# Will this change to a Trainium2 kernel pass its check?

The kernel runs 3 model parts in a row (switch, bloom560, glmedge) on the 8 cores of one Trainium2 chip. It is written with Tile and Bass and kept as a source tree under src/, which a build step joins into one file. The check builds it, runs it in the instruction-level simulator with the race detector on, and compares the outputs with a reference. The source before the change passes.

## The change

~~~diff
--- a/src/bloom/attend.py
+++ b/src/bloom/attend.py
@@ -2,7 +2,7 @@
 from src.common.exchange import Link
 from src.common.kinds import P
 from src.common.linear import evacuate
-ORDER = (1, 3, 2, 7, 6, 5, 4, 0)
+ORDER = (3, 2, 1, 7, 6, 5, 4, 0)
 def open_swap(env, b):
     b["mix_in"] = env.sb("bl_mix_in")
     b["swap"] = Link(env, [b["mix_in"][:]])
--- a/src/bloom/output.py
+++ b/src/bloom/output.py
@@ -4,8 +4,9 @@
 from src.common.order import rows_of
 PARTS = {"odd": (1, slice(0, HALF), slice(0, 1024))} | {n: (0, slice(HALF, P), cols) for n, cols in enumerate(COLS)}
 def clear(env, g):
-    g["y"] = env.sb("gl_y")
-    env.nc.gpsimd.memset(g["y"][:], 0.0)
+    g["y"], g["sum"] = [env.sb(f"gl_y{h}") for h in range(2)], []
+    for y in g["y"]:
+        env.nc.gpsimd.memset(y[:], 0.0)
 def home(env, b, name):
     parity, part, cols = PARTS[name]
     rows, of_rank = rows_of(b["y1_all"][:, :], parity)
@@ -17,18 +18,15 @@
     finish(env, b, False, COLS[0])
     b["link"].run(home(env, b, 0))
     store(env, b, "odd")
-def rest(env, b, marks):
-    sums(env, b, False, COLS[1])()
-    b["link"].run(swap(b, False, COLS[1]))
+def rest(env, b, beside, sends):
+    use = sums(env, b, False, COLS[1])
+    beside()
+    use()
+    b["link"].run(swap(b, False, COLS[1]), *sends())
     store(env, b, 0)
     finish(env, b, False, COLS[1])
     b["link"].run(home(env, b, 1))
-    for mark in marks:
-        mark()
-def last(env, b, g):
-    b["link"].run(b["link"].to_root(g["y"][:, :, :], [(lambda rank: g["y"][:, rank, :], g["sum"][:])]), b["link"].settle(
-        [b["pair"][:, 0].rearrange("p k t -> p (k t)"), b["theirs"][:], b["y1"][:], g["part"][:, :, :, :], g["sum"][:]]))
-    env.nc.sync.dma_start(out=env.outs[2][:, :].rearrange("t (r n) -> t r n", r=8), in_=g["y"][:, :, :])
-    store(env, b, 1)
-    b["link"].close()
+def settle(env, b, g):
+    return b["link"].settle([b["pair"][:, 0].rearrange("p k t -> p (k t)"), b["theirs"][:], b["y1"][:], g["part"][:, :, :, :],
+                             *(x[:] for x in g["sum"])])
 
--- a/src/bloom/project.py
+++ b/src/bloom/project.py
@@ -8,7 +8,7 @@
     b["pair"], b["from"], b["y1_all"] = env.sb("bl_pair"), env.sb("bl_from"), env.nc.dram_tensor("y1_all", [TOKENS, D], BF16)
     g["all"], g["parts"] = env.sb("gl_all"), env.sb("gl_parts")
     b["link"] = Link(env, [b["pair"][:, 1].rearrange("p k t -> p (k t)"), b["from"][:], g["all"][:], g["parts"][:, :, :, :],
-                           b["y1_all"][:, :], g["y"][:, :, :]], 13, tied=False, own=True)
+                           b["y1_all"][:, :], *(y[:, :, :] for y in g["y"])], 14, tied=False, own=True)
 def project_out(env, b):
     nc = env.nc
     x2, row = env.sb("bl_x2"), RowStats(env)
--- a/src/bloom/qkv.py
+++ b/src/bloom/qkv.py
@@ -26,8 +26,7 @@
 class Projections:
     def __init__(self, env, b):
         self.env, self.nc, self.b = env, env.nc, b
-        self.ps = {("k", 1): env.ps("wide", [P, 1024], F32)[:, 0:512], ("q", 1): env.ps("low", [P, 512], F32)[:]}
-        self.ps |= {(name, 0): env.ps("half", [P, 512], F32)[:] for name in "qk"}
+        self.ps = {(name, n): env.ps("low" if n else "half", [P, 512], F32)[:] for n in range(2) for name in "qk"}
         self.vs = [env.ps("mid", [P, 4, P], F32) for _ in range(2)]
     def rows(self, name, part, n):
         for k in range(*PARTS[part]):
@@ -55,18 +54,24 @@
         for n in range(2):
             for name in "qk":
                 p.rows(name, part, n)
-            p.values(part, n)
+        p.values(part, 0)
     p.rows("q", last, 0)
     p.rows("k", last, 0)
     p.copy_q(0, 0, "dve")
     p.copy_k(0)
     p.copy_q(0, 1, "dve")
-    p.rows("k", last, 1)
-    p.copy_k(1)
-    p.rows("q", last, 1)
-    def turn(n):
+    def values(n):
+        if n:
+            for part in range(last):
+                p.values(part, n)
         p.values(last, n)
         evacuate(env, b["v"][n][:], p.vs[n][:], "act")
-        p.copy_q(1, n, "act")
-    return [lambda: turn(0), lambda: turn(1)]
+    def keys():
+        p.rows("k", last, 1)
+        p.copy_k(1)
+    def queries():
+        p.rows("q", last, 1)
+        for head in range(2):
+            p.copy_q(1, head, "act")
+    return [lambda: values(0), lambda: (values(1), keys()), queries]
 
--- a/src/common/attention.py
+++ b/src/common/attention.py
@@ -30,7 +30,7 @@
             return
         unit = self.units[i][1]
         ps = self.s_ps[i] = self.env.ps("wide", [P, 1024], F32)
-        if unit.width < 640:
+        if unit.width < 640 and i > len(self.units) // 2:
             self.nc.tensor.matmul(ps[:, 0:256], lhsT=self.env.consts.ident[:], rhs=self.env.consts.warm[:, 0:256],
                                   start=True, stop=True)
         for n in range(0, unit.width, 512):
--- a/src/common/exchange.py
+++ b/src/common/exchange.py
@@ -1,7 +1,7 @@
 from concourse.bass import Dst, RemoteDMATransfer, Src
 from src.common.kinds import GROUPS
 from src.common.routes import ARMS, CROSSING, ENGINE_PAIRS, FAN_ENGINES, arms, engines_between, rank_of, reach
-RING = 15
+RING = 16
 class Link:
     def __init__(self, env, buffers, count=1, stream=None, tied=True, own=False):
         self.env = env
--- a/src/glm/down.py
+++ b/src/glm/down.py
@@ -1,22 +1,23 @@
 from src.common.kinds import F32, P
 from src.common.linear import evacuate
-from src.glm.config import KF, OUT
+from src.glm.config import HALF_D, KF, OUT
 from src.glm.hidden import flip
 def down(env, g, half_done):
-    nc = env.nc
-    g["part"], g["hid_t"] = env.sb("gl_part"), [env.sb(f"gl_hid_t{n}") for n in range(2)]
-    flip(env, g, 0)
-    for n in range(4):
-        h, cores = n // 2, slice(n % 2 * 4, n % 2 * 4 + 4)
-        ps = env.ps("low" if n % 2 else "mid", [P, 4, OUT // 2], F32)
-        for k in range(KF):
-            if n == 0 and k == KF // 2:
-                flip(env, g, 1)
+    g["part"] = env.sb("gl_part")
+    def products(ps, h, n, ks):
+        for k in ks:
             w = env.w["gl_down"][:, k, :] if k < 4 else env.w["gl_down_late"][:, k - 4, :]
-            nc.tensor.matmul(ps[:], lhsT=g["hid_t"][k // 3][:, k % 3, :],
-                             rhs=w.rearrange("p (s h c) -> p s h c", s=8, h=2)[:, cores, h, :], start=k == 0,
-                             stop=k == KF - 1)
-        evacuate(env, g["part"][:, h, cores, :], ps[:], "act" if n % 2 else "dve")
-        if n == 1:
-            half_done()
+            at = h * HALF_D + n * (HALF_D // 2)
+            env.nc.tensor.matmul(ps[:].rearrange("p s c -> p (s c)"), lhsT=g["hid_t"][k // 3][:, k % 3, :],
+                                 rhs=w[:, at:at + HALF_D // 2], start=k == 0, stop=k == KF - 1)
+    for h in range(2):
+        ps = [env.ps(bank, [P, 4, OUT // 2], F32) for bank in ("mid", "low")]
+        for ks in (range(3), range(3, KF)) if h == 0 else (range(KF),):
+            for n in range(2):
+                products(ps[n], h, n, ks)
+                if h == n == 0 and ks.start == 0:
+                    flip(env, g, 1)
+        for n, on in enumerate(("dve", "act")):
+            evacuate(env, g["part"][:, h, n * 4:n * 4 + 4, :], ps[n][:], on)
+        half_done(h)
 
--- a/src/glm/hidden.py
+++ b/src/glm/hidden.py
@@ -13,15 +13,18 @@
     for n in range(2):
         for name in ("gate", "up"):
             product(name, n, range(4))
-    hid = g["hid"] = env.sb("gl_hid")
+    hid, g["hid_t"] = env.sb("gl_hid"), [env.sb(f"gl_hid_t{n}") for n in range(2)]
+    g["hid"] = hid
     for n in range(2):
-        for name in ("gate", "up"):
-            product(name, n, range(4, 8))
+        product("gate", n, range(4, 8))
+        if n:
+            flip(env, g, 0)
+        product("up", n, range(4, 8))
         act, part = env.sb("gl_act"), slice(n * HALF, (n + 1) * HALF)
         nc.scalar.activation(out=act[:], in_=ps["gate", n][:], func=ACT.Silu, scale=g["scale"][:])
         nc.vector.scalar_tensor_tensor(out=hid[:, part], in0=ps["up", n][:], scalar=g["scale"][:], in1=act[:],
                                        op0=ALU.mult, op1=ALU.mult)
 def flip(env, g, n):
     flipped = transpose_blocks(env, "wide", g["hid"][:, n * HALF:(n + 1) * HALF], KF // 2)
-    evacuate(env, g["hid_t"][n][:], flipped[:], "dve" if n else "act")
+    evacuate(env, g["hid_t"][n][:], flipped[:], "dve")
 
--- a/src/glm/output.py
+++ b/src/glm/output.py
@@ -1,15 +1,18 @@
 import concourse.bass as bass
 from src.common.kinds import ALU, F32, P
 from src.common.linear import accumulate
-from src.glm.config import OUT
+from src.glm.config import HALF_D, OUT
 def spread(env, b, g, h):
     part = g["part"][:, h, :, :].rearrange("p s c -> p (s c)")
     return b["link"].broadcast(g["parts"][:, h, :, :], part, "rearrange", "R p (S n) -> S p R n")
-def total(env, g):
-    ps = env.ps("low", [P, 2, OUT // 2], F32)
-    for h in range(2):
-        accumulate(env, ps[:, h, :], ((env.consts.ident[:], g["parts"][:, h, r, :]) for r in range(8)))
-    g["sum"] = env.sb("gl_sum")
-    env.nc.vector.tensor_tensor(out=g["sum"][:], in0=ps[:].rearrange("p h c -> p (h c)"),
-                                in1=g["all"][:, bass.ds((env.pid & 3) * OUT, OUT)], op=ALU.add)
+def total(env, g, h):
+    ps, out = env.ps("mid" if h else "low", [P, OUT // 2], F32), env.sb(f"gl_sum{h}")
+    accumulate(env, ps[:], ((env.consts.ident[:], g["parts"][:, h, r, :]) for r in range(8)))
+    env.nc.vector.tensor_tensor(out=out[:], in0=ps[:], in1=g["all"][:, bass.ds(env.pid * (OUT // 2), OUT // 2)], op=ALU.add)
+    g["sum"].append(out)
+def home(env, b, g, h):
+    y = g["y"][h]
+    return b["link"].to_root(y[:, :, :], [(lambda rank: y[:, rank, :], g["sum"][h][:])])
+def store(env, g, h):
+    env.nc.sync.dma_start(out=env.outs[2][:, h * HALF_D:(h + 1) * HALF_D], in_=g["y"][h][:].rearrange("p r c -> p (r c)"))
 
--- a/src/glm/plan.py
+++ b/src/glm/plan.py
@@ -13,10 +13,10 @@
     *(Slot(f"gl_ht{half}", (4, 128), "gl.hidden", "gl.hidden") for half in range(2)),
     Slot("gl_act", (FC // 2,), "gl.hidden", "gl.hidden", "f32", bufs=2),
     Slot("gl_hid", (FC,), "gl.hidden", "gl.down"),
-    *(Slot(f"gl_hid_t{n}", (KF // 2, 128), "gl.down", "gl.down") for n in range(2)),
+    *(Slot(f"gl_hid_t{n}", (KF // 2, 128), "gl.hidden", "gl.down") for n in range(2)),
     Slot("gl_part", (2, 8, OUT // 2), "gl.down", "gl.out"),
     Slot("gl_parts", (2, 8, OUT // 2), "bl.proj", "gl.out"),
-    Slot("gl_sum", (OUT,), "gl.out", "gl.out"),
-    Slot("gl_y", (8, OUT), "bl.attn", "gl.out"),
+    *(Slot(f"gl_sum{h}", (OUT // 2,), "bl.last", "gl.out") for h in range(2)),
+    *(Slot(f"gl_y{h}", (8, OUT // 2), "bl.attn", "gl.out") for h in range(2)),
 ]
 
--- a/src/schedule.py
+++ b/src/schedule.py
@@ -134,11 +134,18 @@
     bl_output.even_half(env, b)
     env.enter("gl.down")
     marks = []
-    gl_down.down(env, g, lambda: marks.append(gl_output.spread(env, b, g, 0)))
-    marks.append(gl_output.spread(env, b, g, 1))
+    gl_down.down(env, g, lambda h: marks.append(gl_output.spread(env, b, g, h)))
     env.enter("bl.last")
-    bl_output.rest(env, b, marks)
+    def first_total():
+        marks[0]()
+        gl_output.total(env, g, 0)
+    bl_output.rest(env, b, first_total, lambda: [gl_output.home(env, b, g, 0)])
+    gl_output.store(env, g, 0)
     env.enter("gl.out")
-    gl_output.total(env, g)
-    bl_output.last(env, b, g)
+    marks[1]()
+    gl_output.total(env, g, 1)
+    b["link"].run(gl_output.home(env, b, g, 1), bl_output.settle(env, b, g))
+    gl_output.store(env, g, 1)
+    bl_output.store(env, b, 1)
+    b["link"].close()
 
~~~

## Review

The first question is which files src/ holds, so that the exchange, the plans and the slot allocator can be found.

~~~text
$ wc -l src/*
    1 src/NAME
   40 src/bloom/attend.py
   12 src/bloom/config.py
   76 src/bloom/inputs.py
   80 src/bloom/mlp.py
   53 src/bloom/norm.py
   33 src/bloom/output.py
   44 src/bloom/plan.py
   31 src/bloom/project.py
   71 src/bloom/qkv.py
  206 src/build.py
   64 src/common/arena.py
  125 src/common/attention.py
   50 src/common/consts.py
   40 src/common/env.py
   77 src/common/exchange.py
   15 src/common/kinds.py
   41 src/common/linear.py
   17 src/common/norms.py
   10 src/common/order.py
   74 src/common/pipe.py
   31 src/common/plan.py
   16 src/common/routes.py
   48 src/common/stream.py
   12 src/common/transpose.py
   29 src/common/vectors.py
    9 src/glm/config.py
   21 src/glm/down.py
    9 src/glm/fold.py
   26 src/glm/hidden.py
    8 src/glm/inputs.py
   14 src/glm/output.py
   21 src/glm/plan.py
   17 src/glm/prep.py
   15 src/main.py
  143 src/schedule.py
   46 src/switch/attend.py
   29 src/switch/combine.py
   15 src/switch/config.py
   73 src/switch/experts.py
   55 src/switch/inputs.py
   57 src/switch/plan.py
   22 src/switch/project.py
   83 src/switch/qkv.py
   53 src/switch/route.py
 2012 total
~~~

The listing shows 45 files, with src/common/exchange.py at 77 lines. The next question is how Link hands out semaphores, and what count and own mean.

~~~text
$ cat -n src/common/exchange.py | sed -n '1,77p'
1	from concourse.bass import Dst, RemoteDMATransfer, Src
2	from src.common.kinds import GROUPS
3	from src.common.routes import ARMS, CROSSING, ENGINE_PAIRS, FAN_ENGINES, arms, engines_between, rank_of, reach
4	RING = 15
5	class Link:
6	    def __init__(self, env, buffers, count=1, stream=None, tied=True, own=False):
7	        self.env = env
8	        self.guard = env.tc.collective(replica_groups=GROUPS, shared_outs=buffers, sems=count + own, stream=stream,
9	                                       alternate_barrier_sems=not tied)
10	        self.cc = self.guard.__enter__()
11	        self.sems = list(self.cc.sems)
12	        self.own, self.sent = self.sems.pop() if own else None, [0] * ARMS
13	    def close(self):
14	        self.guard.__exit__(None, None, None)
15	    def take(self, count=1):
16	        taken, self.sems = self.sems[:count], self.sems[count:]
17	        assert len(taken) == count, "open the link with more semaphores"
18	        return taken
19	    def broadcast(self, dst, src, kind, pattern):
20	        (sem,) = self.take()
21	        count = self.cc.remote_dma_broadcast_einops(dst, src, remote_sem=sem, local_sem=self.own, **{kind: pattern})
22	        if self.own:
23	            self.sent = [n + self.env.nc.gpsimd.remote_dma_broadcast_local_sem_inc for n in self.sent]
24	        return lambda: self.cc.wait_inc(sem, count, acquire=[dst])
25	    def run(self, *steps):
26	        for arm in arms(self.env):
27	            for send, _ in steps:
28	                send(arm)
29	        for _, mark in steps:
30	            mark()
31	    def send(self, arm, dst, src, sem, rank):
32	        core, mask = reach(arm, rank)
33	        self.cc.remote_dma(dst, src, remote_sem=sem, pid=core.pnc, routing_id=core.rid, dma_engine_mask=mask,
34	                           local_sem=self.own)
35	        self.sent[arm.logical] += mask.bit_count()
36	    def to_peer(self, dst, src, whole=None):
37	        (sem,) = self.take()
38	        def send(arm):
39	            to, of = (x(rank_of(arm)) if callable(x) else x for x in (dst, src))
40	            self.send(arm, to, of, sem, rank_of(arm) ^ 1)
41	        return send, lambda: self.cc.wait_inc(sem, 16, acquire=[dst if whole is None else whole])
42	    def to_all(self, dst, src, senders):
43	        (sem,) = self.take()
44	        rows = src.shape[0]
45	        def send(arm):
46	            if rank_of(arm) in senders:
47	                first = senders.index(rank_of(arm)) * rows
48	                self.cc.remote_dma_fused(fan_out(arm, sem, dst[first:first + rows], src), local_sem=self.own)
49	                self.sent[arm.logical] += 16
50	        return send, lambda: self.cc.wait_inc(sem, len(senders) * FAN_ENGINES, acquire=[dst])
51	    def to_root(self, every, pieces):
52	        (sem,) = self.take()
53	        def send(arm):
54	            for slot, mine in pieces:
55	                self.send(arm, slot(rank_of(arm)), mine, sem, 0)
56	            if not rank_of(arm):
57	                self.cc.wait_inc(sem, len(pieces) * sum(engines_between(r, 0) for r in range(8)), acquire=[every])
58	        return send, lambda: None
59	    def settle(self, sources):
60	        def wait(arm):
61	            self.cc.wait_inc(self.own, self.sent[arm.logical], acquire_for_writing=sources, block_collective=True)
62	            self.sent[arm.logical] = 0
63	        return wait, lambda: None
64	def root_stores(env, stores):
65	    for arm in arms(env):
66	        if not rank_of(arm):
67	            for out, src in stores:
68	                env.nc.gpsimd.dma_start(out=out, in_=src)
69	def fan_out(arm, recv, slot, src):
70	    near, far = ([pair for pair in ENGINE_PAIRS if bool(pair & CROSSING) == crosses] for crosses in (False, True))
71	    sends = []
72	    for to in range(8):
73	        core, _ = reach(arm, to)
74	        mask = (near if to // 4 == rank_of(arm) // 4 else far).pop()
75	        sends.append(RemoteDMATransfer(srcs=[Src(src)], dma_engine_mask=mask,
76	                                       dsts=[Dst(slot, rid=core.rid, pnc=core.pnc, write_sem=recv.sem)]))
77	    return sends
~~~

The exchange.py lines show that take() asserts on too few semaphores and that settle waits on the own semaphore with a count tracked per arm. The listing shows src/schedule.py with 143 lines. The question is in which order the phases run.

~~~text
$ cat -n src/schedule.py | sed -n '64,143p'
64	    bl_inputs.load_slope(env, b)
65	    env.w.small_loads()
66	    env.consts.orders()
67	    env.enter("sw.attn")
68	    t["v"] = env.sb("sw_v")
69	    v = sw_qkv.values(env, t)
70	    sw_attend.attend(env, t, [lambda: (rest_of_q(), v[0]()), *v[1:]])
71	    sw_attend.swap(env, t)
72	    env.enter("sw.proj")
73	    sw_inputs.share_b(env, t)
74	    busiest.rounds()
75	    env.w.open("sw.proj", keep_warm(env, 5, "low"))
76	    spread(env, t["gm"], t["gm_row"], ("act", "act"))
77	    sw_route.load_most(env, t)
78	    sw_route.setup(env, t)
79	    keep_warm(env, 4)
80	    sw_project.project_out(env, t)
81	    sw_combine.first_tokens(env, t)
82	    sw_project.scale(env, t)
83	    bl_inputs.load_rows(env, b)
84	    env.vec.turn(LATE, late, "v_late")
85	    keep_warm(env, 10)
86	    sw_combine.more_rounds(env, t)
87	    keep_warm(env, 4)
88	    here = env.arrived(t["in"])
89	    env.w.open("experts", here)
90	    bl_inputs.load_folded(env, b, here)
91	    bl_inputs.load_wo(env, b)
92	    env.w.open("experts, late", here)
93	    sw_combine.first_round(env, t, lambda: bl_inputs.alibi(env, b))
94	    env.enter("sw.combine")
95	    bl_qkv.open_share(env, t, b)
96	    bl_inputs.fold_bias(env, b)
97	    env.w.open("gather", keep_warm(env, 2, "wide"))
98	    sw_combine.output(env, t, bl_norm.watch_first(env, t))
99	def bloom(env):
100	    t, b = env.t, env.b
101	    env.enter("bl.norm")
102	    bl_norm.first_norm(env, t, b)
103	    bl_qkv.share(env, b)
104	    bl_inputs.spread_rows(env, b)
105	    bl_inputs.fold_weights(env, b)
106	    bl_qkv.clear_queries(env, b)
107	    bl_qkv.also(env, b, lambda link: sw_combine.home(env, t, link))
108	    keep_warm(env, 14)
109	    env.enter("bl.qkv")
110	    rest_of_v = bl_qkv.project(env, b)
111	    bl_norm.residual(env, t, b)
112	    env.enter("bl.attn")
113	    bl_attend.open_swap(env, b)
114	    bl_output.clear(env, env.g)
115	    bl_attend.attend(env, b, rest_of_v)
116	    bl_attend.swap(env, b)
117	    env.enter("bl.proj")
118	    bl_project.open_link(env, b, env.g)
119	    env.w.open("bl.proj", keep_warm(env, 8))
120	    bl_project.project_out(env, b)
121	    env.enter("bl.hot")
122	    bl_mlp.odd_tokens(env, b)
123	    env.enter("bl.cold")
124	    b["use"] = bl_mlp.even_tokens(env, b)
125	def glm(env):
126	    b, g = env.b, env.g
127	    env.enter("gl.hidden")
128	    gl_prep.turn(env, g)
129	    b["use"]()
130	    b["link"].run(bl_mlp.swap(b, False, bl_mlp.COLS[0]), bl_output.home(env, b, "odd"))
131	    sw_combine.store(env, env.t)
132	    gl_prep.scales(env, g)
133	    gl_hidden.hidden(env, g)
134	    bl_output.even_half(env, b)
135	    env.enter("gl.down")
136	    marks = []
137	    gl_down.down(env, g, lambda: marks.append(gl_output.spread(env, b, g, 0)))
138	    marks.append(gl_output.spread(env, b, g, 1))
139	    env.enter("bl.last")
140	    bl_output.rest(env, b, marks)
141	    env.enter("gl.out")
142	    gl_output.total(env, g)
143	    bl_output.last(env, b, g)
~~~

The question for src/bloom/qkv.py is in which order the banks and engines are used, both before the attention phase and in the two turns that the change makes three.

~~~text
$ cat -n src/bloom/qkv.py | sed -n '1,71p'
1	from src.bloom.config import KQ, NEW, TOKENS
2	from src.common.exchange import Link
3	from src.common.kinds import BF16, F32, P
4	from src.common.linear import evacuate
5	PARTS = ((0, 3), (3, 6))
6	def open_share(env, t, b):
7	    b["hall"] = [env.sb(f"bl_hall{part}") for part in range(len(PARTS))]
8	    t["y0_all"] = env.nc.dram_tensor("y0_all", [TOKENS, NEW], BF16)
9	    b["share"] = Link(env, [*(tile[:].rearrange("p r k t -> p r (k t)") for tile in b["hall"]), t["y0_all"][:, :],
10	                            b["wo"][1][:, :, :].rearrange("p c d -> p (c d)")], len(PARTS) + 2, stream="bloom")
11	def share(env, b):
12	    for mark in [b["share"].broadcast(tile[:].rearrange("p r k t -> p r (k t)"),
13	                                      b["ht"][:, first:last, :].rearrange("p k t -> p (k t)"), "repeat", "R p x -> S p R x")
14	                 for tile, (first, last) in zip(b["hall"], PARTS)]:
15	        mark()
16	def also(env, b, home):
17	    mine, theirs = (wo[:, :, :].rearrange("p c d -> p (c d)") for wo in b["wo"])
18	    b["share"].run(home(b["share"]), b["share"].to_peer(theirs, mine))
19	    b["share"].close()
20	    env.w.open("bl.qkv", env.note())
21	def clear_queries(env, b):
22	    b["q"] = [[env.sb(f"bl_q{head}{n}") for n in range(2)] for head in range(2)]
23	    for n in range(2):
24	        for head in range(2):
25	            env.nc.gpsimd.memset(b["q"][head][n][64 - head * 64:128 - head * 64, :], 0.0)
26	class Projections:
27	    def __init__(self, env, b):
28	        self.env, self.nc, self.b = env, env.nc, b
29	        self.ps = {("k", 1): env.ps("wide", [P, 1024], F32)[:, 0:512], ("q", 1): env.ps("low", [P, 512], F32)[:]}
30	        self.ps |= {(name, 0): env.ps("half", [P, 512], F32)[:] for name in "qk"}
31	        self.vs = [env.ps("mid", [P, 4, P], F32) for _ in range(2)]
32	    def rows(self, name, part, n):
33	        for k in range(*PARTS[part]):
34	            mm = self.nc.tensor.matmul(
35	                self.ps[name, n].rearrange("p (r t) -> p r t", r=4), lhsT=self.b["w" + name][:, k, :],
36	                rhs=self.b["hall"][part][:, n * 4:(n + 1) * 4, k - PARTS[part][0], :], start=k == 0, stop=k == KQ - 1)
37	        return mm
38	    def values(self, part, n):
39	        for i in range(4):
40	            for k in range(*PARTS[part]):
41	                self.nc.tensor.matmul(
42	                    self.vs[n][:, i, :], lhsT=self.b["hall"][part][:, 4 * n + i, k - PARTS[part][0], :],
43	                    rhs=self.b["wv"][:, k, :], start=k == i == 0, stop=k == KQ - 1 and i == 3, skip_group_check=True)
44	    def copy_q(self, n, head, on):
45	        mine = slice(head * 64, head * 64 + 64)
46	        evacuate(self.env, self.b["q"][head][n][mine, :], self.ps["q", n][mine, :], on, scale=0.125,
47	                 bias=self.b["b_q"][mine, :])
48	    def copy_k(self, n):
49	        evacuate(self.env, self.b["k"][n][:], self.ps["k", n], "act", bias=self.b["b_k"][:])
50	def project(env, b):
51	    for name in "kv":
52	        b[name] = [env.sb(f"bl_{name}{n}") for n in range(2)]
53	    p, last = Projections(env, b), len(PARTS) - 1
54	    for part in range(last):
55	        for n in range(2):
56	            for name in "qk":
57	                p.rows(name, part, n)
58	            p.values(part, n)
59	    p.rows("q", last, 0)
60	    p.rows("k", last, 0)
61	    p.copy_q(0, 0, "dve")
62	    p.copy_k(0)
63	    p.copy_q(0, 1, "dve")
64	    p.rows("k", last, 1)
65	    p.copy_k(1)
66	    p.rows("q", last, 1)
67	    def turn(n):
68	        p.values(last, n)
69	        evacuate(env, b["v"][n][:], p.vs[n][:], "act")
70	        p.copy_q(1, n, "act")
71	    return [lambda: turn(0), lambda: turn(1)]
~~~

The question for src/common/attention.py is where the attention loop takes the wide banks.

~~~text
$ cat -n src/common/attention.py | sed -n '1,80p'
1	from dataclasses import dataclass
2	from typing import Any, Callable
3	from src.common.kinds import ACT, ALU, BF16, F32, P, bcast
4	HEAD = 64
5	@dataclass
6	class Unit:
7	    q: Any
8	    k: Callable
9	    v: Callable
10	    bias: Any
11	    width: int
12	    place: int = 0
13	    copy: str = "turns"
14	class Group:
15	    def __init__(self, size, finish: dict, bank="low"):
16	        self.size, self.finish, self.bank, self.ps, self.count = size, finish, bank, None, 0
17	class Step:
18	    def __init__(self, units, flip: Callable, group: Group, bank="low"):
19	        self.units, self.flip, self.group, self.bank = units, flip, group, bank
20	        self.out = self.total = self.inv = None
21	class Pipeline:
22	    def __init__(self, env, layer, steps):
23	        self.env, self.nc, self.layer, self.steps = env, env.nc, layer, steps
24	        self.units = [(step, unit) for step in steps for unit in step.units]
25	        self.s_ps, self.p, self.t_ps, self.pt = {}, {}, {}, {}
26	    def sb(self, name):
27	        return self.env.sb(f"{self.layer}_at_{name}")
28	    def scores(self, i):
29	        if i == len(self.units):
30	            return
31	        unit = self.units[i][1]
32	        ps = self.s_ps[i] = self.env.ps("wide", [P, 1024], F32)
33	        if unit.width < 640:
34	            self.nc.tensor.matmul(ps[:, 0:256], lhsT=self.env.consts.ident[:], rhs=self.env.consts.warm[:, 0:256],
35	                                  start=True, stop=True)
36	        for n in range(0, unit.width, 512):
37	            w = min(512, unit.width - n)
38	            mm = self.nc.tensor.matmul(ps[:, n:n + w], lhsT=unit.q, rhs=unit.k(n // 512, w), start=True, stop=True)
39	            if i == n == 0:
40	                self.env.w.open(f"{self.layer}.attn", mm)
41	    def softmax(self, i):
42	        step, unit = self.units[i]
43	        w, s, top = unit.width, self.sb("s"), self.sb("top")
44	        self.nc.vector.tensor_tensor_reduce(out=s[:, :w], in0=self.s_ps.pop(i)[:, :w], in1=unit.bias, scale=-1.0,
45	                                            scalar=3.0e38, op0=ALU.add, op1=ALU.min, accum_out=top[:])
46	        if step.total is None:
47	            step.total = self.sb("sum")
48	        p = self.p[i] = self.sb("p")
49	        self.nc.scalar.activation(out=p[:, :w], in_=s[:, :w], func=ACT.Exp, bias=top[:], scale=-1.0,
50	                                  accum_out=step.total[:, unit.place:unit.place + 1])
51	    def tiles(self, i):
52	        unit = self.units[i][1]
53	        tiles = unit.width // P
54	        return tiles, tiles if tiles < 4 or unit.copy == "dve" else (tiles + 1) // 2
55	    def flip(self, i):
56	        p, apart, (tiles, cut) = self.p.pop(i), self.units[i][1].copy == "apart", self.tiles(i)
57	        for on in ("act", "dve"):
58	            if on == "act" or apart:
59	                ps = self.env.ps("mid", [P, 8, P], BF16)
60	            self.t_ps[i, on] = ps
61	        for j in (*range(cut, tiles), *range(cut)) if apart else range(tiles):
62	            self.nc.tensor.transpose(self.t_ps[i, "dve" if j < cut else "act"][:, j, :], p[:, j * P:(j + 1) * P],
63	                                     self.env.consts.ident[:])
64	    def copy(self, i, on):
65	        (tiles, cut), ps = self.tiles(i), self.t_ps[i, on]
66	        if on == "dve":
67	            pt = self.pt[i, on] = self.sb("ptd" if cut <= 4 else "pt")
68	            self.nc.vector.tensor_copy(out=pt[:, :cut, :], in_=ps[:, :cut, :])
69	        elif cut < tiles:
70	            pt = self.pt[i, on] = self.sb("pta")
71	            self.nc.scalar.copy(out=pt[:, :tiles - cut, :], in_=ps[:, cut:tiles, :])
72	    def values(self, i):
73	        step, unit = self.units[i]
74	        if step.out is None:
75	            step.out = self.env.ps(step.bank, [P, len(step.units), HEAD], F32)
76	        tiles, cut = self.tiles(i)
77	        for j in range(tiles):
78	            pt = self.pt[i, "dve"][:, j, :] if j < cut else self.pt[i, "act"][:, j - cut, :]
79	            self.nc.tensor.matmul(step.out[:, unit.place, :], lhsT=pt, rhs=unit.v(j), start=j == 0, stop=j == tiles - 1)
80	    def last_of_step(self, i):
~~~

The question for src/bloom/attend.py is how ORDER maps to units, and when a unit first needs keys, queries or values of the second half.

~~~text
$ cat -n src/bloom/attend.py | sed -n '1,40p'
1	from src.common.attention import Group, Pipeline, Step, Unit
2	from src.common.exchange import Link
3	from src.common.kinds import P
4	from src.common.linear import evacuate
5	ORDER = (1, 3, 2, 7, 6, 5, 4, 0)
6	def open_swap(env, b):
7	    b["mix_in"] = env.sb("bl_mix_in")
8	    b["swap"] = Link(env, [b["mix_in"][:]])
9	def attend(env, b, extra):
10	    nc = env.nc
11	    mix_t = b["mix_t"] = env.sb("bl_mix_t")
12	    groups = (ORDER[0:4], ORDER[4:7], ORDER[7:8])
13	    def group_of(i):
14	        return next(n for n, tiles in enumerate(groups) if i in tiles)
15	    def flip(i):
16	        place = sorted(groups[group_of(i)]).index(i)
17	        def end(bank, mix, first, last):
18	            nc.tensor.matmul(bank[:, place, :], lhsT=mix[:], rhs=env.consts.placed[:], start=first, stop=last,
19	                             skip_group_check=True)
20	        return end
21	    def finish(n, first, last, on):
22	        at = sorted(groups[n]).index(first)
23	        return lambda bank: evacuate(env, mix_t[:, first:last + 1, :], bank[:, at:at + last - first + 1, :], on,
24	                                     bias=b["b_v"][:])
25	    def unit(i, head):
26	        part, first, width = slice(head * 64, head * 64 + 64), 896 - i * P, (i + 1) * P
27	        return Unit(b["q"][head][i // 4][:, i % 4 * P:(i % 4 + 1) * P], lambda n, w: b["k"][n][:, 0:w],
28	                    lambda j: b["v"][j // 4][:, j % 4, part], b["bias"][:, head, first:first + width], width, head,
29	                    "dve" if i in ORDER[6:] else "turns")
30	    made = [Group(4, {"a": finish(0, 1, 3, "dve"), "b": finish(0, 7, 7, "act")}), Group(3, {"a": finish(1, 4, 6, "act")}),
31	            Group(1, {"a": finish(2, 0, 0, "dve")})]
32	    steps = [Step([unit(i, 0), unit(i, 1)], flip(i), made[group_of(i)], "wide" if i in ORDER[6:] else "low") for i in ORDER]
33	    Pipeline(env, "bl", steps).run(extra, 14, [
34	        ("scores", 15), ("softmax", 14), ("softmax", 15), ("values", 11), ("flip", 13), ("copy", 12, "dve"), ("scale", 11),
35	        ("values", 12), ("invert", 13), ("copy", 13, "dve"), ("flip", 14), ("flip", 15), ("values", 13), ("end", 11),
36	        ("copy", 14, "dve"), ("copy", 15, "dve"), ("invert", 15), ("values", 14), ("values", 15), ("scale", 13), ("end", 13),
37	        ("finish", 13), ("scale", 15), ("end", 15), ("finish", 15)])
38	def swap(env, b):
39	    b["swap"].broadcast(b["mix_in"][:], b["mix_t"][:], "rearrange", "R p S t -> S p R t")()
40	    b["swap"].close()
~~~

Hazards so far: low banks held by q1 and k1 while attention steps take low, 14 link semaphores plus own, RING at 16, new slots in memory, and late keys. The question is when the three extra turns run relative to the first low and mid allocations in attention.

~~~text
$ cat -n src/common/attention.py | sed -n '80,125p'
80	    def last_of_step(self, i):
81	        return 0 <= i < len(self.units) and self.units[i][0].units[-1] is self.units[i][1]
82	    def invert(self, i):
83	        if self.last_of_step(i):
84	            step, n = self.units[i][0], len(self.units[i][0].units)
85	            step.inv = self.sb("inv")
86	            self.nc.vector.reciprocal(out=step.inv[:, :n], in_=step.total[:, :n])
87	    def scale(self, i):
88	        if self.last_of_step(i):
89	            step, n = self.units[i][0], len(self.units[i][0].units)
90	            step.mix = self.sb("mix")
91	            self.nc.vector.tensor_tensor(out=step.mix[:, :n * HEAD].rearrange("p (n c) -> p n c", n=n), in0=step.out[:],
92	                                         in1=bcast(step.inv[:, :n], HEAD), op=ALU.mult)
93	    def end(self, i):
94	        if self.last_of_step(i):
95	            step, group = self.units[i][0], self.units[i][0].group
96	            if group.ps is None:
97	                group.ps = self.env.ps(group.bank, [P, group.size, P], F32)
98	            group.count += 1
99	            step.flip(group.ps, step.mix, group.count == 1, group.count == group.size)
100	            return group if group.count == group.size else None
101	    def finish(self, i, *names):
102	        group = self.units[i][0].group
103	        for name in names or group.finish:
104	            group.finish[name](group.ps)
105	    def run(self, extra, turns, tail):
106	        self.scores(0)
107	        for i in range(turns):
108	            self.scores(i + 1)
109	            self.softmax(i)
110	            if i < len(extra):
111	                extra[i]()
112	            self.invert(i - 2)
113	            if i >= 3:
114	                self.values(i - 3)
115	            if i >= 1:
116	                self.flip(i - 1)
117	            self.scale(i - 3)
118	            if i >= 1:
119	                self.copy(i - 1, "act")
120	            if i >= 2:
121	                self.copy(i - 2, "dve")
122	            if self.end(i - 4) and i + 1 < turns:
123	                self.finish(i - 4)
124	        for what, *args in tail:
125	            getattr(self, what)(*args)
~~~

The question for src/common/arena.py is how slots get their offsets and what keeps two live slots apart.

~~~text
$ cat -n src/common/arena.py | sed -n '1,64p'
1	from dataclasses import dataclass
2	from math import prod
3	from concourse import mybir
4	from src.common.kinds import BF16, F32, P
5	SBUF_BYTES = 212_863 // 32 * 32
6	SIZE = {"bf16": 2, "f32": 4, "i32": 4}
7	BANKS = {"wide": (0, 2, 2), "half": (2, 1, 2), "mid": (4, 1, 2), "low": (6, 1, 2), "lows": (6, 2, 1)}
8	BANK_BYTES = 2048
9	@dataclass
10	class Slot:
11	    name: str
12	    shape: tuple
13	    first: str
14	    last: str
15	    dtype: str = "bf16"
16	    bufs: int = 1
17	    parts: int = P
18	    @property
19	    def bytes(self):
20	        return -(-prod(self.shape) * SIZE[self.dtype] // 32) * 32
21	def place(slots, order):
22	    at = {stage: i for i, stage in enumerate(order)}
23	    spans = {s.name: (at[s.first], at[s.last]) for s in slots}
24	    assert len(spans) == len(slots), "two slots have one name"
25	    placed, offsets = [], {}
26	    for s in sorted(slots, key=lambda s: (spans[s.name][0] - spans[s.name][1], -s.bytes * s.bufs)):
27	        a, b = spans[s.name]
28	        taken = sorted((o, o + n) for o, n, c, d in placed if c <= b and a <= d)
29	        off = 0
30	        for lo, hi in taken:
31	            if off + s.bytes * s.bufs <= lo:
32	                break
33	            off = max(off, hi)
34	        assert off + s.bytes * s.bufs <= SBUF_BYTES, f"{s.name}: {off} + {s.bytes * s.bufs} bytes do not fit"
35	        placed.append((off, s.bytes * s.bufs, a, b))
36	        offsets[s.name] = off
37	    return offsets
38	class Arena:
39	    def __init__(self, env, slots, order):
40	        self.slots = {s.name: s for s in slots}
41	        self.offsets = place(slots, order)
42	        self.types = {"bf16": BF16, "f32": F32, "i32": mybir.dt.int32}
43	        self.pool = env.stack.enter_context(env.tc.tile_pool(name="arena", bufs=1))
44	        self.banks = env.stack.enter_context(env.tc.psum_pool(name="banks", bufs=1))
45	        self.order, self.now, self.count = list(order), 0, 0
46	    def enter(self, stage):
47	        self.now += 1
48	        assert self.order[self.now - 1] == stage, f"stage {stage} is out of order"
49	    def sbuf(self, name):
50	        s = self.slots[name]
51	        now = self.order[self.now - 1]
52	        live = self.order[self.order.index(s.first):self.order.index(s.last) + 1]
53	        assert now in live, f"{name} lives in {live}, not in {now}"
54	        self.count += 1
55	        return self.pool.tile(
56	            [s.parts, *s.shape], self.types[s.dtype], name=f"{name}_{self.count}", tag=name, bufs=s.bufs,
57	            offset=self.offsets[name])
58	    def psum(self, name, shape, dtype):
59	        first, banks, bufs = BANKS[name]
60	        self.count += 1
61	        assert prod(shape[1:]) * (4 if dtype == F32 else 2) <= banks * BANK_BYTES
62	        return self.banks.tile(
63	            shape, dtype, name=f"{name}_{self.count}", tag=name, bufs=bufs, offset=first * BANK_BYTES,
64	            padded_shape=[P, banks * BANK_BYTES // (4 if dtype == F32 else 2)] if len(shape) == 2 else None)
~~~

In attention.py lines 105 to 123 the first low tile of attention is taken by values at turn 3, after extra[1] at turn 1 and extra[2] at turn 2 have released the low tiles. The arena shows half at banks 2 and 3, inside wide. The question for src/glm/hidden.py is which banks gate and up hold when the moved flip(0) asks for a wide tile.

~~~text
$ cat -n src/glm/hidden.py | sed -n '1,26p'
1	from src.common.kinds import ACT, ALU, F32, P
2	from src.common.linear import evacuate
3	from src.common.transpose import transpose_blocks
4	from src.glm.config import FC, KF, KH
5	HALF = FC // 2
6	def hidden(env, g):
7	    nc = env.nc
8	    ps = {(name, n): env.ps("low" if n else "mid", [P, HALF], F32) for n in range(2) for name in ("gate", "up")}
9	    def product(name, n, ks):
10	        for k in ks:
11	            nc.tensor.matmul(ps[name, n][:], lhsT=g["ht"][k // 4][:, k % 4, :],
12	                             rhs=env.w["gl_" + name][:, k, n * HALF:(n + 1) * HALF], start=k == 0, stop=k == KH - 1)
13	    for n in range(2):
14	        for name in ("gate", "up"):
15	            product(name, n, range(4))
16	    hid = g["hid"] = env.sb("gl_hid")
17	    for n in range(2):
18	        for name in ("gate", "up"):
19	            product(name, n, range(4, 8))
20	        act, part = env.sb("gl_act"), slice(n * HALF, (n + 1) * HALF)
21	        nc.scalar.activation(out=act[:], in_=ps["gate", n][:], func=ACT.Silu, scale=g["scale"][:])
22	        nc.vector.scalar_tensor_tensor(out=hid[:, part], in0=ps["up", n][:], scalar=g["scale"][:], in1=act[:],
23	                                       op0=ALU.mult, op1=ALU.mult)
24	def flip(env, g, n):
25	    flipped = transpose_blocks(env, "wide", g["hid"][:, n * HALF:(n + 1) * HALF], KF // 2)
26	    evacuate(env, g["hid_t"][n][:], flipped[:], "dve" if n else "act")
~~~

Low holds gate and up of n = 1 in hidden while wide is free. The byte placement of the glm and bloom stages is still open, because gl_hid_t and gl_sum now start in an earlier stage and gl_sum and gl_y are each split in two. The question is which Slots src/bloom/plan.py lists, with their stages.

~~~text
$ cat -n src/bloom/plan.py | sed -n '1,44p'
1	from src.bloom.config import D, FH, KD, KF, KQ, SPAN
2	from src.common.arena import Slot
3	BL_SLOTS = [
4	    Slot("bl_wq", (KQ, 128), "sw.proj", "bl.qkv"),
5	    Slot("bl_wk", (KQ, 128), "sw.proj", "bl.qkv"),
6	    Slot("bl_wv", (KQ, 128), "sw.proj", "bl.attn"),
7	    Slot("bl_tail", (3, KQ, 128), "sw.norm", "bl.norm"),
8	    Slot("bl_ga", (2, KQ), "sw.norm", "bl.norm"),
9	    Slot("bl_ba", (2, KQ), "sw.norm", "sw.combine"),
10	    Slot("bl_wo0", (4, D), "sw.proj", "bl.proj"),
11	    Slot("bl_wo1", (4, D), "sw.proj", "bl.proj"),
12	    Slot("bl_up", (KD, FH), "sw.proj", "bl.cold"),
13	    Slot("bl_down", (KF, D), "bl.norm", "bl.last"),
14	    Slot("bl_fold", (KQ, 128), "bl.norm", "bl.norm", "f32", bufs=2),
15	    Slot("bl_ga32", (2, KQ), "bl.norm", "bl.norm", "f32"),
16	    Slot("bl_bq", (1,), "sw.combine", "bl.attn", "f32"),
17	    Slot("bl_bk", (1,), "sw.combine", "bl.attn", "f32"),
18	    Slot("bl_bv", (1,), "sw.combine", "bl.attn", "f32"),
19	    Slot("bl_slope_raw", (2,), "sw.qkv", "bl.attn"),
20	    Slot("bl_slope", (2,), "sw.proj", "bl.attn", "f32"),
21	    Slot("bl_gap_raw", (SPAN,), "sw.proj", "sw.proj", "i32"),
22	    Slot("bl_bias", (2, SPAN), "sw.proj", "bl.attn", "f32"),
23	    Slot("bl_rows", (2, D), "sw.proj", "bl.norm", parts=1),
24	    Slot("bl_bo", (D,), "bl.norm", "bl.proj"),
25	    Slot("bl_bdown", (D,), "bl.norm", "bl.proj"),
26	    Slot("bl_x", (D,), "bl.qkv", "bl.proj", "f32"),
27	    Slot("bl_stats", (4, 6), "sw.combine", "bl.proj", "f32"),
28	    Slot("bl_agg", (2,), "sw.combine", "bl.proj", "f32"),
29	    Slot("bl_rstd", (1,), "sw.combine", "bl.proj", "f32"),
30	    Slot("bl_xh", (D,), "bl.norm", "bl.proj"),
31	    Slot("bl_ht", (KQ, 128), "bl.norm", "bl.qkv"),
32	    *(Slot(f"bl_hall{part}", (8, KQ // 2, 128), "sw.proj", "bl.attn") for part in range(2)),
33	    *(Slot(f"bl_q{head}{n}", (512,), "bl.norm", "bl.attn") for head in range(2) for n in range(2)),
34	    *(Slot(f"bl_k{n}", (512,), "bl.qkv", "bl.attn") for n in range(2)),
35	    *(Slot(f"bl_v{n}", (4, 128), "bl.qkv", "bl.attn") for n in range(2)),
36	    Slot("bl_mix_t", (8, 128), "bl.attn", "bl.proj"),
37	    Slot("bl_mix_in", (8, 128), "bl.attn", "bl.proj"),
38	    Slot("bl_x2", (D,), "bl.proj", "gl.out", "f32"),
39	    Slot("bl_pair", (2, KD, 128), "bl.proj", "bl.cold"),
40	    Slot("bl_hid", (KF, 256), "bl.hot", "bl.last"),
41	    Slot("bl_theirs", (D,), "bl.hot", "gl.out"),
42	    Slot("bl_from", (D,), "bl.proj", "gl.out"),
43	    Slot("bl_y1", (D,), "bl.hot", "gl.out"),
44	]
~~~

The plan gives bl_wq and bl_wk the last stage bl.qkv, while the change moves the last products of half 1, which read them, into turns 1 and 2 of bl.attn. This is a new hazard. The question for src/glm/plan.py is which slots, apart from gl_y, begin in bl.attn and could lie on those bytes.

~~~text
$ cat -n src/glm/plan.py | sed -n '1,21p'
1	from src.common.arena import Slot
2	from src.glm.config import D, FC, HALF_D, KD, KF, OUT
3	GL_SLOTS = [
4	    Slot("gl_gate", (KD, FC), "bl.norm", "gl.hidden"),
5	    Slot("gl_up", (KD, FC), "bl.proj", "gl.hidden"),
6	    Slot("gl_down", (4, D), "bl.hot", "gl.down"),
7	    Slot("gl_down_late", (KF - 4, D), "bl.cold", "gl.down"),
8	    Slot("gl_fold", (FC,), "bl.hot", "bl.cold", bufs=4),
9	    Slot("gl_all", (HALF_D,), "bl.proj", "gl.out"),
10	    Slot("gl_scale", (1,), "gl.hidden", "gl.hidden", "f32"),
11	    Slot("gl_sums", (2,), "gl.hidden", "gl.hidden", "f32"),
12	    Slot("gl_sq", (HALF_D // 2,), "gl.hidden", "gl.hidden", bufs=2),
13	    *(Slot(f"gl_ht{half}", (4, 128), "gl.hidden", "gl.hidden") for half in range(2)),
14	    Slot("gl_act", (FC // 2,), "gl.hidden", "gl.hidden", "f32", bufs=2),
15	    Slot("gl_hid", (FC,), "gl.hidden", "gl.down"),
16	    *(Slot(f"gl_hid_t{n}", (KF // 2, 128), "gl.down", "gl.down") for n in range(2)),
17	    Slot("gl_part", (2, 8, OUT // 2), "gl.down", "gl.out"),
18	    Slot("gl_parts", (2, 8, OUT // 2), "bl.proj", "gl.out"),
19	    Slot("gl_sum", (OUT,), "gl.out", "gl.out"),
20	    Slot("gl_y", (8, OUT), "bl.attn", "gl.out"),
21	]
~~~

The question for src/schedule.py is the order of the stages and of the slot lists handed to place(), which decide the offsets of bl_wq and bl_wk.

~~~text
$ cat -n src/schedule.py | sed -n '1,63p'
1	from src.bloom import attend as bl_attend
2	from src.bloom import inputs as bl_inputs
3	from src.bloom import mlp as bl_mlp
4	from src.bloom import norm as bl_norm
5	from src.bloom import output as bl_output
6	from src.bloom import project as bl_project
7	from src.bloom import qkv as bl_qkv
8	from src.bloom.plan import BL_SLOTS
9	from src.common.env import Env
10	from src.common.linear import keep_warm, spread
11	from src.common.plan import COMMON_SLOTS, attention_slots
12	from src.common.vectors import LATE
13	from src.glm import down as gl_down
14	from src.glm import hidden as gl_hidden
15	from src.glm import inputs as gl_inputs
16	from src.glm import output as gl_output
17	from src.glm import prep as gl_prep
18	from src.glm.plan import GL_SLOTS
19	from src.switch import attend as sw_attend
20	from src.switch import combine as sw_combine
21	from src.switch import inputs as sw_inputs
22	from src.switch import project as sw_project
23	from src.switch import qkv as sw_qkv
24	from src.switch import route as sw_route
25	from src.switch.config import BIAS_A, BIAS_B
26	from src.switch.plan import SW_SLOTS
27	ORDER = ["sw.norm", "sw.qkv", "sw.attn", "sw.proj", "sw.combine", "bl.norm", "bl.qkv", "bl.attn", "bl.proj", "bl.hot",
28	         "bl.cold", "gl.hidden", "gl.down", "bl.last", "gl.out"]
29	def run(tc, ins, outs):
30	    slots = COMMON_SLOTS + SW_SLOTS + BL_SLOTS + GL_SLOTS + attention_slots("sw") + attention_slots("bl")
31	    env = Env(tc, ins, outs, slots, ORDER, sw_inputs.SW_LOADS + bl_inputs.BL_LOADS + gl_inputs.GL_LOADS)
32	    with tc.manual_schedule():
33	        switch(env)
34	        bloom(env)
35	        glm(env)
36	    env.close()
37	def switch(env):
38	    t, b = env.t, env.b
39	    env.enter("sw.norm")
40	    sw_inputs.load_gain(env, t)
41	    env.find_core()
42	    sw_attend.open_swap(env, t)
43	    env.consts.first()
44	    sw_inputs.load_tokens(env, t)
45	    sw_inputs.load_weights(env, t, "qk")
46	    sw_inputs.load_gates(env, t)
47	    sent = sw_qkv.norm(env, t)
48	    sw_inputs.load_weights(env, t, "v", sent)
49	    sw_inputs.load_tables(env, t, sent)
50	    sw_qkv.gained_weights(env, t, "qk", env.nc.vector)
51	    busiest = sw_route.Busiest(env, t)
52	    busiest.masks()
53	    sw_inputs.spread_table(env, t["bias_a"], BIAS_A)
54	    sw_inputs.load_own(env, t, sw_qkv.first_half(env, t))
55	    late = env.vec.load(LATE, "v_late_rows")
56	    env.w.open("start")
57	    env.consts.rest()
58	    sw_attend.prepare(env, t)
59	    sw_qkv.gained_weights(env, t, "v", env.nc.gpsimd)
60	    bl_inputs.clear_folded(env, b)
61	    bl_inputs.load_norm(env, b)
62	    env.enter("sw.qkv")
63	    rest_of_q = sw_qkv.second_half(env, t, (busiest.by_core, lambda: sw_inputs.spread_table(env, t["bias_b"], BIAS_B)))
~~~

The last lines gave the stage order, bl.qkv at index 6 and bl.attn at index 7, and slot lists in which bl_wq and bl_wk end at bl.qkv. The sizes of several switch slots stayed unread, so the exact offsets stay open. Does the build accept weights that are read in bl.attn after their slot has ended?

## Verdict

1. The change moves the last q and k products of half 1 from project() in bl.qkv into extra turns 1 and 2 of attention, in bl.attn. They read bl_wq and bl_wk. bloom/plan.py lines 4 and 5 still end both slots at bl.qkv; bl_wv, bl_hall, bl_bq, bl_bk, bl_bv and bl_bias end at bl.attn.
2. place() (arena.py 25 to 37) may give bytes of slots ended at bl.qkv to slots starting at bl.attn, such as gl_y0, gl_y1 and bl_mix_t. gl_y is placed early because of its long span, and a shorter slot ending at bl.qkv may use the same bytes. Overlap is likely; some sizes were not read. Before, all reads of both weights were traced ahead of bl.attn.
3. clear() allocates and fills gl_y0 and gl_y1, and attend() allocates bl_mix_t, ahead of the extra turns. A new tile on those bytes that is written ahead of them waits for the weights' release, which stands behind later matmuls in the trace. Likely outcome: slots wait for ever. Open: whether Tile lets another engine run ahead instead.
4. PSUM: low is first wanted at turn 3 (attention.py 113 to 114), after queries() at turn 2; hidden holds mid and low while flip takes wide. Closed.
5. Semaphores: one more to_root, one more slot (14). RING at 16: open. The slot hazard weighs most.

Forecast: deadlock.

## The check

~~~text
tile_stack_switch_bloom560_glmedge.py: 43 modules, 1867 lines
E   concourse.bass_interp.DeadlockException: Deadlock detected!
E   Tile bl_at_top_405_3422 (needed by I-3423, InstCustomDveAnt from src/common/attention.py:44) is waiting for a slot of tag 'bl_at_top' of pool 'arena' (bufs=4); live tiles on the bytes of that tag's free slots: bl_wk_330_2397.
E   Tile wide_408_3440 (needed by I-3441, InstMatmult from src/common/attention.py:38) is waiting for a slot of tag 'wide' of pool 'banks' (bufs=2); all of that tag's slots are held by wide_402_3417, wide_403_3419.
E   If the tiles on a line above must be live at the same time, raise bufs= for their tag or give some of them another tag.
E   If tiles on the same bytes must be live at the same time, give one of them other bytes, for example with offset= or a larger ring window.
Core 0 deadlocked waiting for tile slot bl_at_top_405_3422 (space=SB, bytes=4096, tag=Some("bl_at_top_arena_95")) in I-3423
Core 0 deadlocked waiting for tile slot wide_408_3440 (space=PSUM, bytes=524288, tag=Some("wide_banks_98")) in I-3441
(cores stuck: [0]; every core's waits and its program are in check.log)
1 failed
~~~

## Finding the cause

The run answered that the build refuses it: bl_at_top waits for bytes on which bl_wk is live, and step 1 of the verdict named bl_wk as read in bl.attn while its slot ends at bl.qkv. The patch extends the two weight slots to bl.attn. Do both then get bytes that no attention slot shares, within SBUF?

The message names bl_at_top_405, needed by the reduction at src/common/attention.py line 44, waiting on bytes where bl_wk_330 is live. src/bloom/plan.py lines 4 and 5 end bl_wq and bl_wk at bl.qkv, so place() may give their bytes to slots of bl.attn. The change in src/bloom/qkv.py moved rows("k", last, 1) into keys() and rows("q", last, 1) into queries(), which run in turns 1 and 2 of Pipeline.run. softmax takes top tiles in turns 0 and 1, ahead of the last products that read bl_wk, so the top tile waits for a release that stands behind it. The wide tile for the next scores waits on the softmax that needs that top tile; its two slots stay held. The old code read both weights inside project(), in bl.qkv.

~~~diff
--- a/src/bloom/plan.py
+++ b/src/bloom/plan.py
@@ -1,8 +1,8 @@
 from src.bloom.config import D, FH, KD, KF, KQ, SPAN
 from src.common.arena import Slot
 BL_SLOTS = [
-    Slot("bl_wq", (KQ, 128), "sw.proj", "bl.qkv"),
-    Slot("bl_wk", (KQ, 128), "sw.proj", "bl.qkv"),
+    Slot("bl_wq", (KQ, 128), "sw.proj", "bl.attn"),
+    Slot("bl_wk", (KQ, 128), "sw.proj", "bl.attn"),
     Slot("bl_wv", (KQ, 128), "sw.proj", "bl.attn"),
     Slot("bl_tail", (3, KQ, 128), "sw.norm", "bl.norm"),
     Slot("bl_ga", (2, KQ), "sw.norm", "bl.norm"),
~~~

The placement still likely fits in SBUF, since each weight takes only 1536 bytes per partition. The build should then get past the attention stage, and the check likely passes; the ring of 16 collective semaphores is the part that remains least examined.

~~~text
tile_stack_switch_bloom560_glmedge.py: 43 modules, 1867 lines
Relative error of output 0 in the simulator: 3.935e-03
Relative error of output 1 in the simulator: 6.663e-03
Relative error of output 2 in the simulator: 7.668e-03
1 passed
~~~

## Why

The change moved the last k and q products of half 1 in src/bloom/qkv.py from project(), in bl.qkv, into turns 1 and 2 of attention, while src/bloom/plan.py still ended bl_wk and bl_wq at bl.qkv. The build deadlocked: bl_at_top_405, written by a softmax, waited for bytes on which bl_wk_330 was live; the last reads of bl_wk, in keys(), were traced behind the scores matmul that waited for wide_408. With both slots extended to bl.attn, the check passed. The message names bl_wk alone and both ends moved together, so the runs do not show whether bl_wq's shorter span would fail too. Where the reads of bl_wq and bl_wk stood inside the stages their slots declared, the check passed; where the last of them stood one stage later, the build deadlocked.

Read before the verdict: src/common/exchange.py:1-77, src/schedule.py:64-143, src/bloom/qkv.py:1-71, src/common/attention.py:1-80, src/bloom/attend.py:1-40, src/common/attention.py:80-125, src/common/arena.py:1-64, src/glm/hidden.py:1-26, src/bloom/plan.py:1-44, src/glm/plan.py:1-21, src/schedule.py:1-63.
